# Will this change to a Trainium2 kernel pass its check?

The kernel runs 3 model parts in a row (beit, dsv2, gptneo) on the 8 cores of one Trainium2 chip. It is written with Tile and Bass and kept as a source tree under src/, which a build step joins into one file. The check builds it, runs it in the instruction-level simulator with the race detector on, and compares the outputs with a reference. The source before the change passes.

## The change

~~~diff
--- a/src/common/stream.py
+++ b/src/common/stream.py
@@ -1,8 +1,8 @@
 from typing import NamedTuple
 from src.common.order import after
-RING = 70
+RING = 40
 PIECE = 1024
-BYTES, SMALL = 1 << 19, 1 << 16
+BYTES = 1 << 19
 LIMIT = {"w2": 3 << 19, "w4": 3 << 19, "w5": 3 << 20, "w6": 3 << 20}
 class Load(NamedTuple):
     buf: str
@@ -42,25 +42,24 @@
         if not loads:
             return
         groups = {}
-        for i, p in enumerate(p for load in loads for p in cut(load, self.env.sb[load.buf])):
-            groups.setdefault((p.buf, i if p.bytes > SMALL else None), []).append(p)
+        for p in (p for load in loads for p in cut(load, self.env.sb[load.buf])):
+            groups.setdefault(p.buf, []).append(p)
         assert len(groups) <= RING, f"{stage}: {len(groups)} groups"
-        sems = {key: self.sems[(self.turn + i) % RING] for i, key in enumerate(groups)}
+        sems = {buf: self.sems[(self.turn + i) % RING] for i, buf in enumerate(groups)}
         self.turn += len(groups)
-        done = {(sems[key], 16 * len(pieces)): [self.env.sb[key[0]][:]] for key, pieces in groups.items()}
+        done = {(sems[buf], 16 * len(pieces)): [self.env.sb[buf][:]] for buf, pieces in groups.items()}
         with self.env.tc.tile_critical(name=f"stream_{stage.replace('.', '_')}", done=done) as section:
             self._start(groups, sems, LIMIT.get(stage))
         if gate is not None:
             after(self.env.tc, section, gate)
     def _start(self, groups, sems, limit):
         nc, flying = self.env.nc, []
-        for key, pieces in groups.items():
-            size = sum(p.bytes for p in pieces)
-            while flying and limit and sum(s for s, _, _ in flying) + size > limit:
-                _, sem, value = flying.pop(0)
-                nc.sync.wait_ge(sem, value)
-            for p in pieces:
-                getattr(nc, p.queue).dma_start(p.dst, p.src).then_inc(sems[key], 16)
-            if pieces[0].queue == "sync":
-                flying.append((size, sems[key], 16 * len(pieces)))
+        for buf, pieces in groups.items():
+            for i, p in enumerate(pieces):
+                while flying and limit and sum(f[0] for f in flying) + p.bytes > limit:
+                    _, sem, value = flying.pop(0)
+                    nc.sync.wait_ge(sem, value)
+                getattr(nc, p.queue).dma_start(p.dst, p.src).then_inc(sems[buf], 16)
+                if p.queue == "sync":
+                    flying.append((p.bytes, sems[buf], 16 * (i + 1)))
 
--- a/src/gptneo/plan.py
+++ b/src/gptneo/plan.py
@@ -33,9 +33,9 @@
     blocks = lambda ap: ap.rearrange("(j p) n -> p j n", p=128)
     cache = lambda ap: ap.rearrange("b h r e -> r b h e")
     out = [load._replace(at="w4") for load in vectors.loads("neo", VECTORS, ins)]
-    out += [Load("neo.k_past", whole, cache(ins["gptneo_k_past"][:, :, :, :]), "scalar", "w6")]
+    out += [Load("neo.k_past", whole, cache(ins["gptneo_k_past"][:, :, :, :]), at="w6")]
     out += [Load(f"neo.w_{n}", whole, blocks(ins[f"gptneo_w_{n}"][:, :]), at="w6") for n in "qkv"]
-    out.append(Load("neo.v_past", whole, cache(ins["gptneo_v_past"][:, :, :, :]), "scalar", "w6"))
+    out.append(Load("neo.v_past", whole, cache(ins["gptneo_v_past"][:, :, :, :]), at="w6"))
     out.append(Load("neo.w_o", whole, blocks(ins["gptneo_w_o"][:, :]), at="w6"))
     for c in range(4):
         quarter = ins["gptneo_b_o"][c * QUARTER : (c + 1) * QUARTER]
--- a/src/schedule.py
+++ b/src/schedule.py
@@ -93,6 +93,7 @@
     env.phase("dsv2.experts")
     rows = [dsv2_finish.rows(env, a) for a in range(3)]
     env.stream.issue("w5", env.marks["dsv2.h2T_all0"])
+    env.stream.issue("w6")
     run_all(U(0, range(0, 1)))
     steps(N[2])
     barrier()
@@ -107,7 +108,6 @@
     run_all(U(0, range(6, 7)), D(0))
     dsv2_experts.send(env, 0)
     barrier()
-    env.stream.issue("w6", env.marks["dsv2_up0.last"])
     run_all(U(2, range(0, 5)), first)
     barrier()
     run_all(U(2, range(5, 7)), D(2))
~~~

## Review

The change merges each buffer's pieces onto one semaphore, waits for partial counts, and issues stage w6 earlier and without a gate. What does src/common/stream.py hold around cut, the ring of semaphores and issue?

~~~text
$ cat -n src/common/stream.py | sed -n '1,70p'
1	from typing import NamedTuple
2	from src.common.order import after
3	RING = 70
4	PIECE = 1024
5	BYTES, SMALL = 1 << 19, 1 << 16
6	LIMIT = {"w2": 3 << 19, "w4": 3 << 19, "w5": 3 << 20, "w6": 3 << 20}
7	class Load(NamedTuple):
8	    buf: str
9	    dst: object
10	    src: object
11	    queue: str = "sync"
12	    at: str = ""
13	class Piece(NamedTuple):
14	    buf: str
15	    dst: object
16	    src: object
17	    queue: str
18	    bytes: int
19	def cut(load, tile):
20	    dst, n = load.dst(tile), load.src.shape[-1]
21	    k = next(k for k in range(min(n, PIECE), 0, -1) if n % k == 0)
22	    out = []
23	    for c in range(0, n, k):
24	        to, of = dst[..., c : c + k], load.src[..., c : c + k]
25	        rows = max(1, BYTES // (256 * k)) if len(to.shape) == 3 else 1
26	        for j in range(0, to.shape[1], rows) if len(to.shape) == 3 else (None,):
27	            part = slice(j, min(j + rows, to.shape[1])) if j is not None else None
28	            cut_to, cut_of = (to, of) if part is None else (to[:, part], of[:, part])
29	            size = 2
30	            for s in cut_to.shape:
31	                size *= s
32	            out.append(Piece(load.buf, cut_to, cut_of, load.queue, size))
33	    return out
34	class Stream:
35	    def __init__(self, env, loads):
36	        self.env, self.waiting, self.turn = env, {}, 0
37	        self.sems = [env.tc.alloc_semaphore(f"stream{i}") for i in range(RING)]
38	        for load in loads:
39	            self.waiting.setdefault(load.at or env.sb.bufs[load.buf].first, []).append(load)
40	    def issue(self, stage, gate=None):
41	        loads = self.waiting.pop(stage, ())
42	        if not loads:
43	            return
44	        groups = {}
45	        for i, p in enumerate(p for load in loads for p in cut(load, self.env.sb[load.buf])):
46	            groups.setdefault((p.buf, i if p.bytes > SMALL else None), []).append(p)
47	        assert len(groups) <= RING, f"{stage}: {len(groups)} groups"
48	        sems = {key: self.sems[(self.turn + i) % RING] for i, key in enumerate(groups)}
49	        self.turn += len(groups)
50	        done = {(sems[key], 16 * len(pieces)): [self.env.sb[key[0]][:]] for key, pieces in groups.items()}
51	        with self.env.tc.tile_critical(name=f"stream_{stage.replace('.', '_')}", done=done) as section:
52	            self._start(groups, sems, LIMIT.get(stage))
53	        if gate is not None:
54	            after(self.env.tc, section, gate)
55	    def _start(self, groups, sems, limit):
56	        nc, flying = self.env.nc, []
57	        for key, pieces in groups.items():
58	            size = sum(p.bytes for p in pieces)
59	            while flying and limit and sum(s for s, _, _ in flying) + size > limit:
60	                _, sem, value = flying.pop(0)
61	                nc.sync.wait_ge(sem, value)
62	            for p in pieces:
63	                getattr(nc, p.queue).dma_start(p.dst, p.src).then_inc(sems[key], 16)
64	            if pieces[0].queue == "sync":
65	                flying.append((size, sems[key], 16 * len(pieces)))
~~~

The lines show that the old code waits only for a whole group's total, while the new one would wait for 16 * (i + 1) with later pieces on the same semaphore already started. Hazards named: partial counts met by other pieces, reuse of the 40 semaphores, memory of the w6 buffers still live at the earlier issue, and a blocked sync queue. What do the docs say on semaphore races?

~~~text
$ grep -rnE '[Ss]emaphore.*(race|order|wait)|race.*semaphore|same semaphore|partial' docs
(library or docs, not printed)
~~~

The lines of src/common/stream.py did not show where stages are issued. Where in src/ are issue calls and the w5 and w6 loads?

~~~text
$ grep -rnE 'stream\.issue|"w[0-9]"|Stream\(' src
src/main.py:30:        env.stream = Stream(env, [*beit_plan.loads(env), *dsv2_plan.loads(env), *neo_plan.loads(env)])
src/gptneo/plan.py:35:    out = [load._replace(at="w4") for load in vectors.loads("neo", VECTORS, ins)]
src/gptneo/plan.py:36:    out += [Load("neo.k_past", whole, cache(ins["gptneo_k_past"][:, :, :, :]), "scalar", "w6")]
src/gptneo/plan.py:37:    out += [Load(f"neo.w_{n}", whole, blocks(ins[f"gptneo_w_{n}"][:, :]), at="w6") for n in "qkv"]
src/gptneo/plan.py:38:    out.append(Load("neo.v_past", whole, cache(ins["gptneo_v_past"][:, :, :, :]), "scalar", "w6"))
src/gptneo/plan.py:39:    out.append(Load("neo.w_o", whole, blocks(ins["gptneo_w_o"][:, :]), at="w6"))
src/gptneo/plan.py:42:        out.append(Load("neo.b_o", lambda tile, c=c: tile[32 * c : 32 * c + B], quarter.partition_broadcast(B), at="w4"))
src/schedule.py:37:    env.stream.issue("s1")
src/schedule.py:39:    env.stream.issue("s2")
src/schedule.py:40:    env.stream.issue("small")
src/schedule.py:45:        env.stream.issue("s3")
src/schedule.py:63:        env.stream.issue("w2", env.marks["beit.up1"])
src/schedule.py:81:    env.stream.issue("w4", env.marks["dsv2.lift"])
src/schedule.py:95:    env.stream.issue("w5", env.marks["dsv2.h2T_all0"])
src/schedule.py:110:    env.stream.issue("w6", env.marks["dsv2_up0.last"])
src/common/stream.py:6:LIMIT = {"w2": 3 << 19, "w4": 3 << 19, "w5": 3 << 20, "w6": 3 << 20}
src/common/env.py:12:        self.stream.issue(name, gate)
src/dsv2/plan.py:60:    out.append(Load("dsv2.w_lift", whole, blocks(ins["dsv2_w_lift"][:, :]), at="w2"))
src/dsv2/plan.py:61:    out.append(Load("dsv2.w_o", whole, blocks(ins["dsv2_w_o"][:, :]), at="w2"))
src/dsv2/plan.py:65:    for n, shared, windows in (("gate", "sg", (("s3", 0, 13), ("w2", 13, 16))), ("up", "su", (("w2", 0, 5), ("w4", 5, 16)))):
src/dsv2/plan.py:71:    late = {"at": "w5"}
~~~

The documents point to docs/trainium-docs/engines/05-dma-engines.md lines 131 to 152: up to sixteen DMA engines finish independently, so with two DMAs in flight on one semaphore a lower multiple of 16 can be met by a later DMA's early increments. Issue sites are src/schedule.py lines 37 to 110 and src/common/env.py line 12. What exactly does the page say of same-queue DMAs sharing one semaphore?

~~~text
$ cat -n docs/trainium-docs/engines/05-dma-engines.md | sed -n '128,172p'
(library or docs, not printed)
~~~

The page answers: no lower count proves which DMA landed when two in flight share a semaphore. The grep placed the w5 issue at line 95 of src/schedule.py and the w6 issue at line 110. What runs around these lines, and what lies between the old and new places of w6?

~~~text
$ cat -n src/schedule.py | sed -n '30,109p'
30	    "start", "beit.qkv", "beit.attention", "beit.ffn", "dsv2.hand", "dsv2.attention", "dsv2.norm",
31	    "dsv2.experts", "neo.cache", "neo.last", "neo.attention", "end",
32	]
33	def first_half(env):
34	    env.phase("start")
35	    norms.load_tables(env)
36	    warm.spin(env, 34)
37	    env.stream.issue("s1")
38	    env.load_own([*beit_plan.own_loads(env), *dsv2_plan.own_loads(env)])
39	    env.stream.issue("s2")
40	    env.stream.issue("small")
41	    env.phase("beit.qkv")
42	    with env.ex.open("beit", [env.sb[n] for n in (*beit_plan.LANDING, *dsv2_plan.HANDED)], 14):
43	        weave(beit_norm.run(env), beit_qkv.run(env))
44	        env.phase("beit.attention")
45	        env.stream.issue("s3")
46	        attention = [beit_attention.run(env, t) for t in ORDER]
47	        next(attention[0])
48	        beit_qkv.values(env)
49	        pipeline(attention)
50	        beit_norm.own(env)
51	        beit_project.fold_bias(env)
52	        warm.spin(env, 6)
53	        run_all(beit_project.run(env, 0), beit_project.run(env, 1))
54	        env.tc.no_sync_barrier()
55	        env.phase("beit.ffn")
56	        env.vec.turn("dsv2")
57	        dsv2_fold.tables(env)
58	        dsv2_fold.run(env)
59	        U = lambda t: beit_ffn.run(env, t)
60	        F = lambda t: beit_finish.run(env, t)
61	        warm.spin(env, 4)
62	        pipeline([U(1), U(2), U(3)])
63	        env.stream.issue("w2", env.marks["beit.up1"])
64	        env.phase("dsv2.hand")
65	        weave(F(1), U(0))
66	        norms.load_tables(env, env.marks["beit.up0.last"])
67	        run_all(F(2), F(3), dsv2_hand.run(env), F(0))
68	        warm.spin(env, 8)
69	def second_half(env):
70	    env.phase("dsv2.attention")
71	    landing = [env.sb[n] for n in (*beit_plan.LANDING_LATE, *dsv2_plan.LANDING, *neo_plan.LANDING)]
72	    with env.ex.open("dsv2", landing, 14):
73	        last_attention(env, *experts(env, *second_attention(env)))
74	def second_attention(env):
75	    stages = (dsv2_query.run, dsv2_lift.run, dsv2_attention.run, dsv2_project.run, dsv2_project.norm)
76	    Q, L, A, P, N = ([stage(env, a) for a in range(3)] for stage in stages)
77	    first = [beit_finish.rows(env, t) for t in range(4)]
78	    steps(*first[1:])
79	    steps(*Q)
80	    steps(L[0], Q[0], A[0])
81	    env.stream.issue("w4", env.marks["dsv2.lift"])
82	    steps(L[1], A[0], L[2], A[0], Q[2], P[0], A[2], Q[1], first[1], A[2], A[1], first[2], A[2])
83	    env.phase("dsv2.norm")
84	    steps(N[0], A[1], N[0])
85	    env.tc.no_sync_barrier()
86	    steps(P[2], first[3], A[1], P[1])
87	    run_all(*first[1:])
88	    return N, first[0]
89	def experts(env, N, first):
90	    stages = (dsv2_experts.up, dsv2_experts.down, dsv2_finish.run)
91	    U, D, F = ((lambda a, *columns, stage=stage: stage(env, a, *columns)) for stage in stages)
92	    barrier = env.tc.no_sync_barrier
93	    env.phase("dsv2.experts")
94	    rows = [dsv2_finish.rows(env, a) for a in range(3)]
95	    env.stream.issue("w5", env.marks["dsv2.h2T_all0"])
96	    run_all(U(0, range(0, 1)))
97	    steps(N[2])
98	    barrier()
99	    run_all(U(0, range(1, 3)), N[2])
100	    barrier()
101	    run_all(U(0, range(3, 5)))
102	    steps(N[1])
103	    barrier()
104	    run_all(U(0, range(5, 6)), N[1])
105	    barrier()
106	    beit_finish.send_first(env)
107	    run_all(U(0, range(6, 7)), D(0))
108	    dsv2_experts.send(env, 0)
109	    barrier()
~~~

w6 moves from line 110, after the barrier() of line 109, to right after w5. The grep showed that src/dsv2/plan.py line 71 sends its late loads at w5. Which buffers do they fill, and which other stages have groups of several pieces?

~~~text
$ cat -n src/dsv2/plan.py | sed -n '1,80p'
1	from src.common import vectors
2	from src.common.arena import Buf
3	from src.common.stream import Load
4	from src.common.types import BF, F32, SHARE
5	from src.dsv2.hand import BLOCKS
6	from src.dsv2.config import D, EXPERT, HEADS, HID, KH, KL, KT, KVW, LIFTW, MT, OWN, QW, SHARED, T, TT, VECTORS
7	LAST = ("dsv2.experts", "neo.cache", "dsv2.experts")
8	BUFS = [
9	    *vectors.bufs("dsv2", VECTORS, "dsv2.experts"),
10	    Buf("dsv2.w_q", (2, KH, QW), BF, "start", "beit.ffn"),
11	    Buf("dsv2.w_kv", (2, KH, KVW), BF, "start", "dsv2.hand"),
12	    Buf("dsv2.wf_q", (KH, QW), BF, "beit.ffn", "dsv2.attention"),
13	    *(Buf(f"dsv2.{n}", (TT, 32), BF, "start", "beit.ffn") for n in ("cos", "sin")),
14	    *(Buf(f"dsv2.{n}_own", (32,), BF, "start", "beit.ffn", OWN) for n in ("cos", "sin")),
15	    Buf("dsv2.wide", (TT, 128), BF, "beit.ffn", "beit.ffn"),
16	    *(Buf(f"dsv2.{n}T", (T,), BF, "beit.ffn", "dsv2.attention") for n in ("cos", "sin")),
17	    *(Buf(f"dsv2.{n}_ownT", (OWN,), BF, "beit.ffn", "dsv2.hand") for n in ("cos", "sin")),
18	    Buf("dsv2.latT_own", (BLOCKS, OWN), BF, "dsv2.hand", "dsv2.attention"),
19	    Buf("dsv2.qT", (HEADS, T), BF, "dsv2.attention", "dsv2.norm"),
20	    Buf("dsv2.q_raw", (T,), BF, "dsv2.attention", "dsv2.norm"),
21	    Buf("dsv2.q_norm", (T,), F32, "dsv2.attention", "dsv2.norm"),
22	    Buf("dsv2.q_sin", (T,), F32, "dsv2.attention", "dsv2.norm"),
23	    Buf("dsv2.q_rotT", (T,), BF, "dsv2.attention", "dsv2.norm"),
24	    Buf("dsv2.w_lift", (KL, LIFTW), BF, "start", "dsv2.attention"),
25	    Buf("dsv2.lat_flat", (KL, T), BF, "dsv2.attention", "dsv2.norm"),
26	    Buf("dsv2.kT", (HEADS, T), BF, "dsv2.attention", "dsv2.norm"),
27	    Buf("dsv2.k_rotT", (T,), BF, "dsv2.attention", "dsv2.norm"),
28	    Buf("dsv2.v", (TT, 256), BF, "dsv2.attention", "dsv2.norm"),
29	    *(Buf(f"dsv2.p{i}", (T,), BF, "dsv2.attention", "dsv2.norm") for i in range(4)),
30	    *(Buf(f"dsv2.pT{i}", (HEADS, TT, 128), BF, "dsv2.attention", "dsv2.norm") for i in range(2)),
31	    Buf("dsv2.mixT", (TT, HEADS, 128), BF, "dsv2.attention", "dsv2.norm"),
32	    Buf("dsv2.w_o", (2, D), BF, "start", "dsv2.norm"),
33	    *(Buf(f"dsv2.part{i}", (D,), BF, "dsv2.attention", "neo.attention") for i in range(2)),
34	    Buf("dsv2.x2T", (TT, KT, SHARE), F32, "dsv2.norm", "end"),
35	    Buf("dsv2.h2T", (TT, KT, SHARE), BF, "dsv2.norm", "dsv2.experts"),
36	    Buf("dsv2.gate", (T,), BF, "start", "neo.cache"),
37	    Buf("dsv2.gate_mixed", (T,), BF, "start", "neo.cache"),
38	    Buf("dsv2.w_gate", (KT, HID), BF, "start", "neo.cache"),
39	    Buf("dsv2.w_up", (KT, HID), BF, "beit.ffn", "neo.cache"),
40	    *(Buf(f"dsv2.{n}{i}", (128,), BF, "dsv2.experts", "neo.attention") for n in ("silu", "lifted") for i in range(3)),
41	    *(Buf(f"dsv2.hid{a}", (MT, 128), BF, "dsv2.experts", "neo.last" if a == 1 else LAST[a]) for a in range(TT)),
42	    Buf("dsv2.w_down", (MT, D), BF, "dsv2.norm", "neo.attention"),
43	    *(Buf(f"dsv2.yT{a}", (SHARE, KT), BF, "dsv2.experts", "end") for a in range(TT)),
44	    *(Buf(f"dsv2.y_rows{a}", (D,), BF, first, "end") for a, first in enumerate(("neo.cache", "neo.last", "neo.last"))),
45	    Buf("dsv2.hT", (8, KH, OWN), BF, "beit.qkv", "dsv2.norm"),
46	    Buf("dsv2.latT", (8, BLOCKS, OWN), BF, "beit.qkv", "dsv2.attention"),
47	    Buf("dsv2.parts", (TT, D), BF, "dsv2.attention", "end"),
48	    *(Buf(f"dsv2.h2T_all{a}", (8, KT, SHARE), BF, "dsv2.attention", "end") for a in range(TT)),
49	]
50	HANDED = ("dsv2.hT", "dsv2.latT")
51	LANDING = ("dsv2.parts", *(f"dsv2.h2T_all{a}" for a in range(TT)))
52	def loads(env):
53	    ins = env.ins
54	    whole = lambda tile: tile[:]
55	    blocks = lambda ap: ap.rearrange("(j p) n -> p j n", p=128)
56	    halves = lambda ap: ap.rearrange("(h j p) n -> p h j n", h=2, p=128)
57	    out = vectors.loads("dsv2", VECTORS, ins)
58	    out += [Load(f"dsv2.{n}", whole, ins[f"dsv2_{n}"][:, :].rearrange("(a p) c -> p a c", p=128)) for n in ("cos", "sin")]
59	    out += [Load(f"dsv2.w_{n}", lambda tile, h=h: tile[:, h], halves(ins[f"dsv2_w_{n}"][:, :])[:, h], at=at) for n, at in (("kv", "s1"), ("q", "s2")) for h in (0, 1)]
60	    out.append(Load("dsv2.w_lift", whole, blocks(ins["dsv2_w_lift"][:, :]), at="w2"))
61	    out.append(Load("dsv2.w_o", whole, blocks(ins["dsv2_w_o"][:, :]), at="w2"))
62	    gates = ins["dsv2_gates"][:, :].rearrange("t x -> (t x)")
63	    out.append(Load("dsv2.gate", whole, gates.partition_broadcast(128)))
64	    out.append(Load("dsv2.gate_mixed", lambda tile: tile[:64, :], gates.partition_broadcast(64)))
65	    for n, shared, windows in (("gate", "sg", (("s3", 0, 13), ("w2", 13, 16))), ("up", "su", (("w2", 0, 5), ("w4", 5, 16)))):
66	        for at, a, b in windows:
67	            for cols, src in ((slice(0, EXPERT), ins[f"dsv2_w_{n}"][0]), (slice(EXPERT, HID), ins[f"dsv2_w_{shared}"][:, :])):
68	                dst = lambda tile, a=a, b=b, cols=cols: tile[:, a:b, cols]
69	                out.append(Load(f"dsv2.w_{n}", dst, blocks(src)[:, a:b, :], at=at))
70	    down, shared, full = ins["dsv2_w_down"][0], ins["dsv2_w_sd"][:, :], EXPERT // 128
71	    late = {"at": "w5"}
72	    out.append(Load("dsv2.w_down", lambda tile: tile[:, :full, :], blocks(down[: full * 128]), **late))
73	    out.append(Load("dsv2.w_down", lambda tile: tile[:64, full, :], down[full * 128 :], **late))
74	    out.append(Load("dsv2.w_down", lambda tile: tile[64:, full, :], shared[:64], **late))
75	    out.append(Load("dsv2.w_down", lambda tile: tile[: SHARED - 64, full + 1, :], shared[64:], **late))
76	    return [load._replace(at=load.at or "small") for load in out]
77	def own_loads(env):
78	    return [(f"dsv2.{n}_own", TT, env.ins[f"dsv2_{n}"][:, :].rearrange("(a s t) c -> s a t c", a=TT, s=8)) for n in ("cos", "sin")]
~~~

The earlier grep showed that src/gptneo/plan.py lines 36 to 39 give w6 its loads. From which phase do those buffers live?

~~~text
$ cat -n src/gptneo/plan.py | sed -n '1,50p'
1	from src.common import vectors
2	from src.common.arena import Buf
3	from src.common.stream import Load
4	from src.common.types import BF, F32
5	from src.gptneo.config import B, D, DH, HEADS, KT, PAIRS, PAST, QUARTER, VECTORS
6	BUFS = [
7	    *vectors.bufs("neo", VECTORS, "neo.attention", "dsv2.attention"),
8	    Buf("neo.k_past", (B, HEADS, DH), BF, "dsv2.experts", "neo.attention"),
9	    Buf("neo.kT", (HEADS, B, PAST), BF, "neo.attention", "neo.attention"),
10	    *(Buf(f"neo.w_{n}", (KT, HEADS * DH), BF, "dsv2.experts", "neo.attention") for n in "qkv"),
11	    Buf("neo.v_past", (B, HEADS, DH), BF, "dsv2.experts", "neo.attention"),
12	    Buf("neo.w_o", (HEADS, D), BF, "dsv2.experts", "neo.attention"),
13	    Buf("neo.b_o", (QUARTER,), BF, "dsv2.attention", "end"),
14	    Buf("neo.hT", (KT, B), BF, "neo.cache", "neo.attention"),
15	    Buf("neo.q", (PAIRS,), BF, "neo.attention", "neo.attention"),
16	    Buf("neo.kv", (2, PAIRS), F32, "neo.attention", "neo.attention"),
17	    Buf("neo.qk", (PAIRS,), F32, "neo.attention", "neo.attention"),
18	    Buf("neo.s", (PAIRS,), F32, "neo.attention", "neo.attention"),
19	    Buf("neo.p", (PAST + 1,), F32, "neo.attention", "neo.attention", PAIRS),
20	    Buf("neo.p_new", (PAIRS,), BF, "neo.attention", "neo.attention", PAIRS),
21	    Buf("neo.pT", (PAIRS,), BF, "neo.attention", "neo.attention"),
22	    Buf("neo.new", (PAIRS,), F32, "neo.attention", "neo.attention"),
23	    Buf("neo.mixT", (PAIRS,), BF, "neo.attention", "neo.attention"),
24	    Buf("neo.part", (D,), BF, "neo.attention", "end", B),
25	    Buf("neo.base", (QUARTER,), F32, "neo.attention", "end"),
26	    Buf("neo.y", (QUARTER,), BF, "neo.attention", "end"),
27	    Buf("neo.parts", (D,), BF, "dsv2.attention", "end"),
28	]
29	LANDING = ("neo.parts",)
30	def loads(env):
31	    ins = env.ins
32	    whole = lambda tile: tile[:]
33	    blocks = lambda ap: ap.rearrange("(j p) n -> p j n", p=128)
34	    cache = lambda ap: ap.rearrange("b h r e -> r b h e")
35	    out = [load._replace(at="w4") for load in vectors.loads("neo", VECTORS, ins)]
36	    out += [Load("neo.k_past", whole, cache(ins["gptneo_k_past"][:, :, :, :]), "scalar", "w6")]
37	    out += [Load(f"neo.w_{n}", whole, blocks(ins[f"gptneo_w_{n}"][:, :]), at="w6") for n in "qkv"]
38	    out.append(Load("neo.v_past", whole, cache(ins["gptneo_v_past"][:, :, :, :]), "scalar", "w6"))
39	    out.append(Load("neo.w_o", whole, blocks(ins["gptneo_w_o"][:, :]), at="w6"))
40	    for c in range(4):
41	        quarter = ins["gptneo_b_o"][c * QUARTER : (c + 1) * QUARTER]
42	        out.append(Load("neo.b_o", lambda tile, c=c: tile[32 * c : 32 * c + B], quarter.partition_broadcast(B), at="w4"))
43	    return out
~~~

src/gptneo/plan.py lines 8 to 12 start the w6 buffers at dsv2.experts. The lines of src/common/stream.py pass a done dictionary to tile_critical. The lines on 05-dma-engines.md state the hardware rule; the simulator's treatment was not shown. Which lines of the documents speak of the race detector, and what do the done counts require?

~~~text
$ grep -rnE '[Rr]ace detector|`done|done=' docs/trainium-docs/programming-models
(library or docs, not printed)
~~~

Lines 140 to 160 of 02-tile.md are where the grep put the rules for done. How does a section with done treat its own waits, its counts and another section's use of the same semaphore?

~~~text
$ cat -n docs/trainium-docs/programming-models/02-tile.md | sed -n '114,173p'
(library or docs, not printed)
~~~

02-tile.md lines 157 and 168 to 169 settle that Tile rebases a body's waits for shared ring semaphores and leaves ordering inside the body to the kernel. PIECE and BYTES were read. What decides how many pieces dsv2.w_down at w5 is cut into?

~~~text
$ cat -n src/dsv2/config.py | sed -n '1,40p'
1	from src.common.types import WAY8
2	T, D, HALF = 384, 2048, 1024
3	HEADS, NOPE, ROPE, DV, LORA = 2, 128, 64, 128, 512
4	QW, KVW, LIFTW = HEADS * (NOPE + ROPE), LORA + ROPE, HEADS * (NOPE + DV)
5	EXPERT, SHARED = 704, 176
6	HID = EXPERT + SHARED
7	TT, KH, KT, KL, MT = T // 128, HALF // 128, D // 128, LORA // 128, 7
8	OWN = 48
9	PROJECTED, FED = (0, 0, 1), (1, 1, 0)
10	EPS = 1e-6
11	SCALE = 0.093819419
12	SPEC = {
13	    "dsv2_w_q": (None, WAY8), "dsv2_w_lift": (None, WAY8), "dsv2_w_o": (WAY8, None), "dsv2_gates": (None, WAY8),
14	    "dsv2_w_gate": (WAY8, None, None), "dsv2_w_up": (WAY8, None, None), "dsv2_w_down": (WAY8, None, None),
15	    "dsv2_w_sg": (None, WAY8), "dsv2_w_su": (None, WAY8), "dsv2_w_sd": (WAY8, None),
16	}
17	VECTORS = [("g_a", "dsv2_g_a", 2 * KH), ("g_c", "dsv2_g_c", KL), ("g_m", "dsv2_g_m", KT)]
~~~

src/dsv2/config.py gives D 2048 and MT 7. The detector's own rule stays unread, and the w6 byte offsets stay open.

## Verdict

1. The change keys groups by buffer, so all pieces that a buffer has in one stage share one semaphore; it throttles by piece with wait_ge at 16 * (i + 1), shrinks the ring to 40, moves w6 right behind w5 without a gate and puts the neo caches on sync.
2. Before, a piece above SMALL had its own semaphore and each throttle wait took the group's full count (stream.py lines 46 and 65).
3. Now stage w2 holds dsv2.w_lift and then dsv2.w_o. w_lift has 4 x 512 columns, 524288 bytes, one piece. w_o has 2 x 2048, cut at 1024 columns into two pieces of 524288. These three fill the limit 3 << 19. Later w_gate pieces first wait for w_lift, then for w_o at 16 while its second piece is in flight. Stage w5 does the like with w_down.
4. 05-dma-engines.md line 152 says that a later DMA's early increments can meet such a count; for a listed semaphore, Tile raises the value in the body's own wait_ge by what the semaphore had counted when the section began (02-tile.md line 157) and leaves the order of the body's instructions against each other to the kernel (line 169).
5. Ring reuse: with done=, Tile makes the body's increment of a listed semaphore wait for the full count of the section before (02-tile.md line 157); closed.
6. Early w6: the buffers live from dsv2.experts (src/gptneo/plan.py lines 8 to 12), and with done= Tile orders an instruction of the body behind what came before on the tensors that this instruction accesses (02-tile.md line 153). Their offsets and a cycle on the sync queue were not worked out; open, weighed lower.
7. The partial count weighs most; the detector likely reports a semaphore race, though its own rule was not read.

Forecast: semaphore race.

## The check

~~~text
tile_stack_beit_dsv2_gptneo.py: 46 modules, 1427 lines
E   concourse.bass_interp.WorkerRaceCondition: Worker process crashed during simulation: 1 (exit code 1), 2 (exit code 1), 3 (exit code 1), 4 (exit code 1), 5 (exit code 1), 6 (exit code 1), 7 (exit code 1), 8 (exit code 1)
E   Worker 1 raised bass_rust.SemaphoreRace: SP (I-1175) waits for semaphore $131 stream21 >= 16, which can be met by SP (I-1170) (incremented it to 16) and also by SP (I-1171) (incremented it to 32): on hardware the wait may pass after either.
E   (The other workers' errors are in this exception's `raised`, and on stderr.)
1 failed
~~~

## Finding the cause

The check raised SemaphoreRace on stream21 at a wait for 16 that I-1170 and I-1171 can both meet. Which instructions does check.log name for these?

~~~text
$ grep -rnE 'SemaphoreRace|I-117[0-9]|stream21|w_o' check.log
4:INFO: coresim shared blob: 0.04GiB/core x 8 cores = 0.32GiB (poisoned at alloc) less 0.13GiB of inputs used in place; top mems: dsv2_w_up=0.00GiB, dsv2_w_gate=0.00GiB, dsv2_w_down=0.00GiB, dsv2_w_kv=0.00GiB, beit_w_o=0.00GiB, out_1=0.00GiB, dsv2_w_q=0.00GiB, dsv2_parts_1436=0.00GiB; the run needs 0.2GiB (extra 0.0GiB
30:bass_rust.SemaphoreRace: SP (I-1175) waits for semaphore $131 stream21 >= 16, which can be met by SP (I-1170) (incremented it to 16) and also by SP (I-1171) (incremented it to 32): on hardware the wait may pass after either.
44:bass_rust.SemaphoreRace: SP (I-1175) waits for semaphore $131 stream21 >= 16, which can be met by SP (I-1170) (incremented it to 16) and also by SP (I-1171) (incremented it to 32): on hardware the wait may pass after either.
58:bass_rust.SemaphoreRace: SP (I-1175) waits for semaphore $131 stream21 >= 16, which can be met by SP (I-1170) (incremented it to 16) and also by SP (I-1171) (incremented it to 32): on hardware the wait may pass after either.
72:bass_rust.SemaphoreRace: SP (I-1175) waits for semaphore $131 stream21 >= 16, which can be met by SP (I-1170) (incremented it to 16) and also by SP (I-1171) (incremented it to 32): on hardware the wait may pass after either.
86:bass_rust.SemaphoreRace: SP (I-1175) waits for semaphore $131 stream21 >= 16, which can be met by SP (I-1170) (incremented it to 16) and also by SP (I-1171) (incremented it to 32): on hardware the wait may pass after either.
100:bass_rust.SemaphoreRace: SP (I-1175) waits for semaphore $131 stream21 >= 16, which can be met by SP (I-1170) (incremented it to 16) and also by SP (I-1171) (incremented it to 32): on hardware the wait may pass after either.
114:bass_rust.SemaphoreRace: SP (I-1175) waits for semaphore $131 stream21 >= 16, which can be met by SP (I-1170) (incremented it to 16) and also by SP (I-1171) (incremented it to 32): on hardware the wait may pass after either.
128:bass_rust.SemaphoreRace: SP (I-1175) waits for semaphore $131 stream21 >= 16, which can be met by SP (I-1170) (incremented it to 16) and also by SP (I-1171) (incremented it to 32): on hardware the wait may pass after either.
143:E   Worker 1 raised bass_rust.SemaphoreRace: SP (I-1175) waits for semaphore $131 stream21 >= 16, which can be met by SP (I-1170) (incremented it to 16) and also by SP (I-1171) (incremented it to 32): on hardware the wait may pass after either.
149:INFO     concourse:_compat.py:1108 coresim shared blob: 0.04GiB/core x 8 cores = 0.32GiB (poisoned at alloc) less 0.13GiB of inputs used in place; top mems: dsv2_w_up=0.00GiB, dsv2_w_gate=0.00GiB, dsv2_w_down=0.00GiB, dsv2_w_kv=0.00GiB, beit_w_o=0.00GiB, out_1=0.00GiB, dsv2_w_q=0.00GiB, dsv2_parts_1436=0.00GiB; the
~~~

The output names stream21 but no buffer. What does the changed src/common/stream.py now hold from issue to the end?

~~~text
$ cat -n src/common/stream.py | sed -n '38,66p'
38	        for load in loads:
39	            self.waiting.setdefault(load.at or env.sb.bufs[load.buf].first, []).append(load)
40	    def issue(self, stage, gate=None):
41	        loads = self.waiting.pop(stage, ())
42	        if not loads:
43	            return
44	        groups = {}
45	        for p in (p for load in loads for p in cut(load, self.env.sb[load.buf])):
46	            groups.setdefault(p.buf, []).append(p)
47	        assert len(groups) <= RING, f"{stage}: {len(groups)} groups"
48	        sems = {buf: self.sems[(self.turn + i) % RING] for i, buf in enumerate(groups)}
49	        self.turn += len(groups)
50	        done = {(sems[buf], 16 * len(pieces)): [self.env.sb[buf][:]] for buf, pieces in groups.items()}
51	        with self.env.tc.tile_critical(name=f"stream_{stage.replace('.', '_')}", done=done) as section:
52	            self._start(groups, sems, LIMIT.get(stage))
53	        if gate is not None:
54	            after(self.env.tc, section, gate)
55	    def _start(self, groups, sems, limit):
56	        nc, flying = self.env.nc, []
57	        for buf, pieces in groups.items():
58	            for i, p in enumerate(pieces):
59	                while flying and limit and sum(f[0] for f in flying) + p.bytes > limit:
60	                    _, sem, value = flying.pop(0)
61	                    nc.sync.wait_ge(sem, value)
62	                getattr(nc, p.queue).dma_start(p.dst, p.src).then_inc(sems[buf], 16)
63	                if p.queue == "sync":
64	                    flying.append((p.bytes, sems[buf], 16 * (i + 1)))
~~~

Semaphores per piece in the throttled stages must fit RING 40, and the counts of w4 were not read. How many vector loads does src/common/vectors.py make per list?

~~~text
$ cat -n src/common/vectors.py | sed -n '1,40p'
1	from src.common.arena import Buf
2	from src.common.banks import TURN
3	from src.common.stream import Load
4	from src.common.types import BF, F32
5	def bufs(layer, columns, last, first="start"):
6	    n = sum(c[2] for c in columns)
7	    return [
8	        Buf(f"{layer}.vec_rows", (128,), BF, first, last, n),
9	        Buf(f"{layer}.vec", (n,), F32, first, last),
10	    ]
11	def loads(layer, columns, ins, queue="sync"):
12	    out, at = [], 0
13	    for _, source, n in columns:
14	        out.append(Load(f"{layer}.vec_rows", lambda tile, at=at, n=n: tile[at : at + n], ins[source][:].rearrange("(j p) -> j p", p=128), queue))
15	        at += n
16	    return out
17	class Vectors:
18	    def __init__(self, env, layers):
19	        self.env, self.start, self.count = env, {}, {}
20	        for layer, columns in layers.items():
21	            at = 0
22	            for name, _, n in columns:
23	                self.start[f"{layer}.{name}"] = (layer, at, n)
24	                at += n
25	            self.count[layer] = at
26	    def turn(self, layer):
27	        env, n = self.env, self.count[layer]
28	        ps = env.ps.take(TURN, (n,), BF)
29	        env.nc.tensor.transpose(ps[:], env.sb[f"{layer}.vec_rows"][:], env.k["eye"][:n, :n])
30	        env.nc.vector.tensor_copy(env.sb[f"{layer}.vec"][:], ps[:])
31	    def __call__(self, name, j=None):
32	        layer, at, n = self.start[name]
33	        tile = self.env.sb[f"{layer}.vec"]
34	        return tile[:, at : at + n] if j is None else tile[:, at + j : at + j + 1]
35	    def spread(self, name, count):
36	        n = self.start[name][2]
37	        return self(name).unsqueeze(2).to_broadcast([128, n, count])
~~~

check.log lines 30 to 143 name the two increments but no buffer; vectors.py gives one load per listed vector, so stage w4 likely stays below 40 groups. src/common/stream.py lines 46 and 64 show the shared semaphore and the partial count. Does a semaphore per piece in throttled stages cure the race, and does anything else then fail?

SP waits at I-1175 for stream21 >= 16, and both I-1170 (which brought it to 16) and I-1171 (32) can meet that wait. Line 46 of src/common/stream.py now groups the pieces of a buffer in one stage under p.buf, so their DMAs raise one semaphore. Line 64 records 16 * (i + 1) for each piece on the sync queue, and line 61 waits for the oldest of these, for w_o at 16 while its second piece is in flight. With both DMAs in flight, increments of the second can help to fill the count, so 16 does not prove that the first piece landed. The log names no buffer; dsv2.w_o in stage w2, two pieces of 524288 bytes, is likely the one. The grouping in line 46 together with the per-piece count in line 64 set it off; the move of w6 has no part in this wait.

~~~diff
--- a/src/common/stream.py
+++ b/src/common/stream.py
@@ -42,24 +42,24 @@
         if not loads:
             return
         groups = {}
-        for p in (p for load in loads for p in cut(load, self.env.sb[load.buf])):
-            groups.setdefault(p.buf, []).append(p)
+        for i, p in enumerate(p for load in loads for p in cut(load, self.env.sb[load.buf])):
+            groups.setdefault((p.buf, i if stage in LIMIT else None), []).append(p)
         assert len(groups) <= RING, f"{stage}: {len(groups)} groups"
-        sems = {buf: self.sems[(self.turn + i) % RING] for i, buf in enumerate(groups)}
+        sems = {key: self.sems[(self.turn + i) % RING] for i, key in enumerate(groups)}
         self.turn += len(groups)
-        done = {(sems[buf], 16 * len(pieces)): [self.env.sb[buf][:]] for buf, pieces in groups.items()}
+        done = {(sems[key], 16 * len(pieces)): [self.env.sb[key[0]][:]] for key, pieces in groups.items()}
         with self.env.tc.tile_critical(name=f"stream_{stage.replace('.', '_')}", done=done) as section:
             self._start(groups, sems, LIMIT.get(stage))
         if gate is not None:
             after(self.env.tc, section, gate)
     def _start(self, groups, sems, limit):
         nc, flying = self.env.nc, []
-        for buf, pieces in groups.items():
+        for key, pieces in groups.items():
             for i, p in enumerate(pieces):
                 while flying and limit and sum(f[0] for f in flying) + p.bytes > limit:
                     _, sem, value = flying.pop(0)
                     nc.sync.wait_ge(sem, value)
-                getattr(nc, p.queue).dma_start(p.dst, p.src).then_inc(sems[buf], 16)
+                getattr(nc, p.queue).dma_start(p.dst, p.src).then_inc(sems[key], 16)
                 if p.queue == "sync":
-                    flying.append((p.bytes, sems[buf], 16 * (i + 1)))
+                    flying.append((p.bytes, sems[key], 16 * (i + 1)))
 
~~~

The check likely passes: each throttled piece has its own semaphore, so a wait for 16 can be met by one DMA. Unthrottled stages keep one semaphore per buffer, and the ring stays at 40. The remaining risk is the early, ungated w6, whose queue order was not worked out.

~~~text
tile_stack_beit_dsv2_gptneo.py: 46 modules, 1427 lines
Relative error of output 0 in the simulator: 3.436e-03
Relative error of output 1 in the simulator: 5.898e-03
Relative error of output 2 in the simulator: 6.364e-03
1 passed
~~~

The fix was run again with one part left out at a time (lines of the changed kernel):
- src/common/stream.py:45: needed; without it: E   KeyError: 'b'
- src/common/stream.py:48: not needed, the check passes without it.
- src/common/stream.py:50: needed; without it: E   KeyError: ('beit.in0', None)
- src/common/stream.py:57: needed; without it: E   NameError: name 'key' is not defined
- src/common/stream.py:62: needed; without it: E   NameError: name 'buf' is not defined
- src/common/stream.py:64: needed; without it: E   NameError: name 'buf' is not defined

What is left of the fix, which passes:

~~~diff
--- a/src/common/stream.py
+++ b/src/common/stream.py
@@ -42,24 +42,24 @@
         if not loads:
             return
         groups = {}
-        for p in (p for load in loads for p in cut(load, self.env.sb[load.buf])):
-            groups.setdefault(p.buf, []).append(p)
+        for i, p in enumerate(p for load in loads for p in cut(load, self.env.sb[load.buf])):
+            groups.setdefault((p.buf, i if stage in LIMIT else None), []).append(p)
         assert len(groups) <= RING, f"{stage}: {len(groups)} groups"
         sems = {buf: self.sems[(self.turn + i) % RING] for i, buf in enumerate(groups)}
         self.turn += len(groups)
-        done = {(sems[buf], 16 * len(pieces)): [self.env.sb[buf][:]] for buf, pieces in groups.items()}
+        done = {(sems[key], 16 * len(pieces)): [self.env.sb[key[0]][:]] for key, pieces in groups.items()}
         with self.env.tc.tile_critical(name=f"stream_{stage.replace('.', '_')}", done=done) as section:
             self._start(groups, sems, LIMIT.get(stage))
         if gate is not None:
             after(self.env.tc, section, gate)
     def _start(self, groups, sems, limit):
         nc, flying = self.env.nc, []
-        for buf, pieces in groups.items():
+        for key, pieces in groups.items():
             for i, p in enumerate(pieces):
                 while flying and limit and sum(f[0] for f in flying) + p.bytes > limit:
                     _, sem, value = flying.pop(0)
                     nc.sync.wait_ge(sem, value)
-                getattr(nc, p.queue).dma_start(p.dst, p.src).then_inc(sems[buf], 16)
+                getattr(nc, p.queue).dma_start(p.dst, p.src).then_inc(sems[key], 16)
                 if p.queue == "sync":
-                    flying.append((p.bytes, sems[buf], 16 * (i + 1)))
+                    flying.append((p.bytes, sems[key], 16 * (i + 1)))
 
~~~

## Why

In src/common/stream.py the change grouped a buffer's pieces of one stage under p.buf, so their DMAs raised one semaphore. In stages with a limit, _start waited on nc.sync for 16 * (i + 1), less than the group's total when further pieces followed. The check raised SemaphoreRace: SP's wait for stream21 >= 16 (I-1175) could be met by I-1170 and also by I-1171. The message names no tile; dsv2.w_o in stage w2 is likely. With one semaphore per piece in the stages of LIMIT, the check passed, with RING at 40 and w6 still early and ungated. In these runs, a throttle wait for part of a semaphore's count, with a later piece's DMA already started on it, failed, while throttle waits for the full count of a group's semaphore held.

Read before the verdict: src/common/stream.py:1-70, docs/trainium-docs/engines/05-dma-engines.md:128-172, src/schedule.py:30-109, src/dsv2/plan.py:1-80, src/gptneo/plan.py:1-50, docs/trainium-docs/programming-models/02-tile.md:114-173, src/dsv2/config.py:1-40.
